# Will this change to a Trainium2 kernel pass its check?

The kernel runs 3 model parts in a row (llama1b, internvit, internlm) on the 8 cores of one Trainium2 chip. It is written with Tile and Bass and kept as a source tree under src/, which a build step joins into one file. The check builds it, runs it in the instruction-level simulator with the race detector on, and compares the outputs with a reference. The source before the change passes.

## The change

~~~diff
--- a/src/common/attention.py
+++ b/src/common/attention.py
@@ -1,19 +1,17 @@
-from src.common.arena import Banks
 from src.common.base import ACT, ALU, BF16, F32, P, X, blocks
 from src.common.flip import flip
 class Attention:
-    def __init__(self, k, prefix, heads, tiles, q, key, v, put, causal):
-        self.kit, self.prefix, self.heads, self.tiles, self.q, self.k, self.v, self.put, self.causal = k, prefix, heads, tiles, q, key, v, put, causal
-    def banks(self, s, wide, flips, av):
-        arena = self.kit.arena
-        self.s, self.flips, self.av = Banks(arena, "s", s[0], s[1], wide), Banks(arena, "pT", *flips), Banks(arena, "av", *av)
-        self.wide = wide * 512
+    def __init__(self, k, prefix, heads, tiles, q, key, v, put, causal, banks):
+        self.kit, self.prefix, self.heads, self.tiles, self.q, self.k, self.v, self.put, self.causal, self.banks = k, prefix, heads, tiles, q, key, v, put, causal, banks
+    def bank(self, item, which, shape, dtype=F32):
+        of = self.banks(item["i"])[which]
+        return self.kit.arena.bank(of[item["n"] % len(of)], shape, dtype, ("s", "pT", "av")[which])
     def keys(self, i):
         return (i + 1) * P if self.causal else self.tiles * P
     def score(self, item):
         kit, i, h = self.kit, item["i"], item["h"]
         nc, mm, c, q, keys = kit.nc, kit.nc.tensor.matmul, kit.consts, self.q(h, i), self.keys(i)
-        s, full = self.s.get([P, self.wide]), keys - P if self.causal else keys
+        s, full = self.bank(item, 0, [P, -(-keys // 512) * 512]), keys - P if self.causal else keys
         for a, n in blocks(full, 512):
             mm(s[:, a : a + n], lhsT=q, rhs=self.k(h, a, a + n), start=True, stop=True)
         if self.causal:
@@ -25,7 +23,7 @@
         nc.scalar.activation(out=item["p"][:], in_=s[:, :keys], func=ACT.Exp, bias=top, accum_out=total)
     def turn(self, item):
         kit, keys = self.kit, self.keys(item["i"])
-        ps = self.flips.get([P, keys], BF16)
+        ps = self.bank(item, 1, [P, keys], BF16)
         for a, _ in blocks(keys, P):
             flip(kit, ps[:, a : a + P], item["p"][:, a : a + P])
         item["pT"] = kit.arena.get(self.prefix + ".pT", [P, keys], BF16)
@@ -41,7 +39,7 @@
         av = item["av"][:].rearrange("p (h e) -> p h e", h=n)
         kit.nc.vector.tensor_tensor(out=item["mix"][:], in0=av, in1=stat[:, 1, :n].unsqueeze(2).to_broadcast([P, n, 64]), op=ALU.mult)
     def finish(self, item):
-        ps = self.flips.get([P, self.heads // 2, P], BF16)
+        ps = self.bank(item, 1, [P, self.heads // 2, P], BF16)
         for a in range(self.heads // 2):
             flip(self.kit, ps[:, a, :], item["mix"][:, 2 * a : 2 * a + 2, :].rearrange("p h e -> p (h e)"))
         self.put(item["i"], ps)
@@ -52,7 +50,7 @@
             if n < len(todo):
                 i, h = todo[n]
                 if h == 0:
-                    shared = dict(stat=self.kit.arena.get(self.prefix + ".stat", [P, 2, 4], F32), av=self.av.get([P, self.heads * 64]))
+                    shared = dict(stat=self.kit.arena.get(self.prefix + ".stat", [P, 2, 4], F32), av=self.bank(dict(i=i, n=i), 2, [P, self.heads * 64]))
                 items.append(dict(i=i, h=h, n=n, **shared))
                 self.score(items[n])
             if 1 <= n <= len(todo):
--- a/src/common/consts.py
+++ b/src/common/consts.py
@@ -10,7 +10,7 @@
 PLAN = [
     ("c.ident", 256, 1, "load", "end"), ("c.mask", 256, 1, "load", "l.attn1"), ("c.perm", 256, 1, "load", "l.attn0"), ("c.small", 64, 8, "load", "end"),
     ("c.bn", 48, 2, "load", "end"), ("c.rows", 256, 1, "load", "l.attn0"), ("c.vecs", 4 * N_ROWS, 1, "load", "end"), ("c.identf", 512, 1, "load", "l.attn0"),
-    ("c.onesf", 512, 1, "load", "l.attn0"), ("c.pair", 512, 1, "load", "l.up0"), ("c.pick", 2 * PICK, 1, "load", "end"), ("c.half", 32, 1, "load", "end"),
+    ("c.onesf", 512, 1, "load", "l.attn0"), ("c.pair", 512, 1, "load", "l.up0"), ("c.pick", 2 * PICK, 1, "load", "end"), ("c.half", 32, 1, "load", "end"), ("c.row", 256, 1, "load", "end"),
 ]
 class Consts:
     def __init__(self, k):
@@ -23,6 +23,9 @@
         make_identity(nc, self.identf[:])
         nc.vector.memset(self.onesf[:], 1.0)
         make_causal_mask(nc, self.mask[:], mask_val=-1e30)
+        self.first_row = arena.get("c.row", [P, P], BF16)
+        nc.vector.memset(self.first_row[:], 0.0)
+        nc.vector.memset(self.first_row[0:1, :], 1.0)
     def fetch_vectors(self, k):
         self.rows, self.at, r = k.arena.get("c.rows", [N_ROWS, P], BF16), {}, 0
         for name, n in ROWS:
--- a/src/common/stream.py
+++ b/src/common/stream.py
@@ -1,9 +1,17 @@
 from src.common.base import BF16, P
+RING = 24
+class Stream:
+    def __init__(self, tc):
+        self.tc, self.n = tc, 0
+        self.sems = [tc.alloc_semaphore(f"weights{i}") for i in range(RING)]
+    def start(self, tile, dst, src):
+        sem, self.n = self.sems[self.n % RING], self.n + 1
+        with self.tc.tile_critical(name=f"load{self.n}", done={(sem, 16): [tile]}):
+            self.tc.nc.sync.dma_start(out=dst, in_=src).then_inc(sem, 16)
 def load(k, s, loads):
     for name, buffer, source, tiles, cols, step in loads:
         w = k.arena.get(buffer, [P, tiles, cols], BF16)
         setattr(s, name, w)
         for f in range(0, tiles, step):
-            src = k.ins[source][f * P : (f + step) * P, :].rearrange("(k p) f -> p k f", p=P)
-            k.nc.sync.dma_start(out=w[:, f : f + step, :], in_=src)
+            k.stream.start(w, w[:, f : f + step, :], k.ins[source][f * P : (f + step) * P, :].rearrange("(k p) f -> p k f", p=P))
 
--- a/src/internvit/attend.py
+++ b/src/internvit/attend.py
@@ -12,19 +12,20 @@
         at += owners * w
     return out
 def start(k, s):
-    nc, arena, half = k.nc, k.arena, lambda h: slice(h * 64, h * 64 + 64)
+    nc, arena = k.nc, k.arena
     s.mixT = [arena.get("v.mixT", [P, CORES, 64], BF16) for _ in range(2)]
     s.mixA = [arena.get("v.mixA", [P, CORES, 64], BF16) for _ in range(2)]
     for mix in s.mixT:
         nc.gpsimd.memset(mix[:], 0.0)
+def run(k, s):
+    nc, half = k.nc, lambda h: slice(h * 64, h * 64 + 64)
     def put(i, ps):
         for at, width, owners, r, row in pieces(i):
             dst = s.mixT[0 if i < 2 else 1][:, r : r + owners, row : row + width]
             nc.scalar.copy(dst, ps[:, 0, at : at + owners * width].rearrange("p (r m) -> p r m", r=owners))
-    s.attention = Attention(k, "v", HEADS, TILES, lambda h, i: s.q[half(h), i * P : (i + 1) * P], lambda h, a, b: s.k[half(h), a:b], lambda h, j: s.v[:, j, half(h)], put, False)
-    s.attention.banks((0, 4), 2, (4, 1), (5, 1))
-def run(s, group):
-    return s.attention.run(range(2) if group == 0 else range(2, TILES))
+    banks = lambda i: ((0, 2), (4,), (5,))
+    q = lambda h, i: s.q[:, i * P : (i + 1) * P]
+    return Attention(k, "v", HEADS, TILES, q, lambda h, a, b: s.k[:, h, a:b], lambda h, j: s.v[:, j, half(h)], put, False, banks).run(range(TILES))
 def send(x, s, group):
     x.scatter((s.mixA[group][:], s.mixT[group][:], "R p S m -> S p R m"))
 
--- a/src/internvit/down.py
+++ b/src/internvit/down.py
@@ -1,4 +1,4 @@
-from src.common.base import ALU, BF16, P
+from src.common.base import ALU, BF16, F32, P
 from src.common.matmul import chain, links
 from src.internvit.config import D, KH, TILES
 ROWS = {1: (0, 0, 32), 2: (0, 32, 64), 3: (1, 64, 128)}
@@ -16,13 +16,15 @@
     return slice(tiles[0] - 1, tiles[-1])
 def send(x, s, tiles):
     x.scatter((s.recv[:, part(tiles), :], s.send[:, part(tiles), :], "R (S i) j f -> S (R i) j f"))
-def total(k, s, base, tiles, banks):
+def total(k, s, tiles, banks):
     nc = k.nc
     half, a, b = ROWS[tiles[0]]
     rows, at = slice(a, b), 64 * half
     for n in range(2):
         ps, cols = banks.get([P, 512]), slice(n * 512, (n + 1) * 512)
-        chain(k, ps[at : at + 64, :], ((k.consts.picker(j % 3), s.recv[:, j - 1, cols]) for j in tiles), at=at)
-        nc.vector.tensor_tensor(out=s.x1[rows, cols], in0=ps[rows, :], in1=s.ls_m[rows, cols], op=ALU.mult)
-        nc.vector.tensor_tensor(out=s.y[rows, cols], in0=s.x1[rows, cols], in1=base[rows, cols], op=ALU.add)
+        pairs = [(k.consts.picker(j % 3), s.recv[:, j - 1, cols]) for j in tiles] + [(k.consts.first_row[:, :64], s.b_down[:, cols])]
+        chain(k, ps[at : at + 64, :], pairs, at=at)
+        t = k.arena.get("v.t", [P, 512], F32)
+        nc.vector.tensor_tensor(out=t[rows, :], in0=ps[rows, :], in1=s.ls_m[rows, cols], op=ALU.mult)
+        nc.vector.tensor_tensor(out=s.y[rows, cols], in0=t[rows, :], in1=s.x1[rows, cols], op=ALU.add)
 
--- a/src/internvit/norm.py
+++ b/src/internvit/norm.py
@@ -1,5 +1,5 @@
 from src.common import norms
-from src.common.base import ALU, BF16, F32, P
+from src.common.base import BF16, P
 from src.common.flip import flip_row, put
 from src.internvit.config import COUNT, D, EPS, KD, OWN, ROW
 def half(group):
@@ -18,11 +18,4 @@
         put(k, hT[:, f, :], ps[:, f, own], vec(gain, f), vec(bias, f), "scalar" if f % 3 == 2 else "vector")
     x.gather((s.hA[group][:], hT[:], "R p k m -> S p k (R m)"))
     yield
-def base(k, buffer, src, bias, scale):
-    out = k.arena.get(buffer, [P, D], F32)
-    for group in range(2):
-        rows = half(group)
-        k.nc.gpsimd.tensor_tensor(out=out[rows, :], in0=bias[rows, :], in1=scale[rows, :], op=ALU.mult)
-        k.nc.gpsimd.tensor_tensor(out=out[rows, :], in0=out[rows, :], in1=src[rows, :], op=ALU.add)
-    return out
 
--- a/src/internvit/oproj.py
+++ b/src/internvit/oproj.py
@@ -4,12 +4,13 @@
 from src.internvit.norm import half
 def start(k, s):
     s.x1 = k.arena.get("v.x1", [P, D], F32)
-def run(k, s, group, base, bank):
+def run(k, s, group, x, bank):
     nc, rows = k.nc, half(group)
     for n in range(2):
         ps, cols = k.arena.bank(bank + n, [P, 512], name="o"), slice(n * 512, (n + 1) * 512)
-        yield from links(k, ps[rows, :], ((s.mixA[group][:, f, :], s.w_o[:, f, cols]) for f in range(KD)), at=64 * group)
+        pairs = [(s.mixA[group][:, f, :], s.w_o[:, f, cols]) for f in range(KD)] + [(k.consts.first_row[:, :64], s.b_o[:, cols])]
+        yield from links(k, ps[rows, :], pairs, at=64 * group)
         nc.vector.tensor_tensor(out=s.x1[rows, cols], in0=ps[rows, :], in1=s.ls_a[rows, cols], op=ALU.mult)
-        nc.vector.tensor_tensor(out=s.x1[rows, cols], in0=s.x1[rows, cols], in1=base[rows, cols], op=ALU.add)
+        nc.vector.tensor_tensor(out=s.x1[rows, cols], in0=s.x1[rows, cols], in1=x[rows, cols], op=ALU.add)
     yield
 
--- a/src/internvit/plan.py
+++ b/src/internvit/plan.py
@@ -2,9 +2,9 @@
 PLAN = [
     ("v.w_q", KD * 256, 1, "l.up1", "v.qkv"), ("v.w_k", KD * 256, 1, "l.up1", "v.qkv"), ("v.w_v", KD * 256, 1, "l.up1", "v.qkv"),
     ("v.w_o", KD * D * 2, 1, "l.up1", "v.oproj"), ("v.w_up", KD * HID * 2, 1, "l.down1", "v.up"), ("v.w_down", KH * D * 2, 1, "l.down1", "v.down"),
-    ("v.rows_a", D * 2, 2, "v.qkv", "v.oproj"), ("v.rows_m", D * 2, 2, "v.attn", "v.down"), ("v.b_v", 256, 1, "l.up1", "v.qkv"), ("v.base_a", D * 4, 1, "v.attn", "v.oproj"), ("v.base_m", D * 4, 1, "v.up", "v.down"),
+    ("v.rows_a", D * 2, 2, "v.qkv", "v.oproj"), ("v.rows_m", D * 2, 2, "v.attn", "v.down"), ("v.b_v", 256, 1, "l.up1", "v.qkv"), ("v.t", 2048, 2, "v.up", "v.down"),
     ("v.h", D * 2, 2, "l.up1", "v.up"), ("v.hT", KD * 96, 2, "l.up1", "v.up"), ("v.hA0", KD * 512, 1, "l.up1", "v.up"), ("v.hA1", KD * 768, 1, "l.up1", "v.up"),
-    ("v.bq", 8, 1, "l.down1", "v.qkv"), ("v.q", N * 2, 1, "l.down1", "v.attn"), ("v.k", N * 2, 1, "l.down1", "v.attn"), ("v.v", TILES * 256, 1, "l.down1", "v.attn"),
+    ("v.bq", 8, 1, "l.down1", "v.qkv"), ("v.q", N * 2, 1, "l.down1", "v.attn"), ("v.k", N * 4, 1, "l.down1", "v.attn"), ("v.v", TILES * 256, 1, "l.down1", "v.attn"),
     ("v.p", N * 2, 3, "v.attn", "v.attn"), ("v.pT", N * 2, 3, "v.attn", "v.attn"), ("v.stat", 32, 4, "v.attn", "v.attn"), ("v.mix", 256, 2, "v.attn", "v.attn"),
     ("v.mixT", 8 * 128, 2, "v.attn", "v.oproj"), ("v.mixA", 8 * 128, 2, "v.attn", "v.oproj"),
     ("v.x1", D * 4, 1, "v.attn", "v.down"), ("v.hid", KH * N * 2, 1, "v.up", "v.down"),
--- a/src/internvit/qkv.py
+++ b/src/internvit/qkv.py
@@ -3,17 +3,24 @@
 from src.internvit.config import COUNT, FIRST, GROUP_TILES, KD, N, TILES
 def start(k, s):
     arena = k.arena
-    s.q, s.k, s.v = arena.get("v.q", [P, N], BF16), arena.get("v.k", [P, N], BF16), arena.get("v.v", [P, TILES, P], BF16)
+    s.q, s.k, s.v = arena.get("v.q", [P, N], BF16), arena.get("v.k", [P, 2, N], BF16), arena.get("v.v", [P, TILES, P], BF16)
+    for h in range(2):
+        k.nc.gpsimd.memset(s.k[64 - 64 * h : 128 - 64 * h, h, :], 0.0)
     s.b_q = arena.get("v.bq", [P, 1], F32)
     k.nc.vector.tensor_scalar(out=s.b_q[:], in0=k.consts.vec("internvit_b_q"), scalar1=0.125, scalar2=None, op0=ALU.mult)
 def run(k, s, group, banks):
     nc, h, first, count = k.nc, s.hA[group], FIRST[group], COUNT[group]
-    for dst, w, scale, bias in ((s.q, s.w_q, 0.125, s.b_q[:]), (s.k, s.w_k, 1.0, k.consts.vec("internvit_b_k"))):
+    cols, every = slice(first, first + count), slice(0, P)
+    for dsts, w, scale, bias in (
+        ([(every, s.q[:, cols])], s.w_q, 0.125, s.b_q),
+        ([(rows, s.k[rows, h, cols]) for h, rows in enumerate((slice(0, 64), slice(64, P)))], s.w_k, 1.0, k.consts.vec("internvit_b_k")),
+    ):
         ps = banks.get([P, count])
         yield from links(k, ps[:], ((w[:, f, :], h[:, f, :]) for f in range(KD)))
-        nc.scalar.activation(out=dst[:, first : first + count], in_=ps[:], func=ACT.Identity, scale=scale, bias=bias)
+        for rows, dst in dsts:
+            nc.scalar.activation(out=dst, in_=ps[rows, :], func=ACT.Identity, scale=scale, bias=bias[rows, :])
     for t in range(GROUP_TILES[group]):
         ps = banks.get([P, P])
-        yield from links(k, ps[:], ((h[:, f, t * P : (t + 1) * P], s.w_v[:, f, :]) for f in range(KD)))
-        nc.vector.tensor_tensor(out=s.v[:, first // P + t, :], in0=ps[:], in1=s.b_v[:], op=ALU.add)
+        yield from links(k, ps[:], [(h[:, f, t * P : (t + 1) * P], s.w_v[:, f, :]) for f in range(KD)] + [(k.consts.first_row[:], s.b_v[:])])
+        nc.vector.tensor_copy(s.v[:, first // P + t, :], ps[:])
 
--- a/src/llama1b/attend.py
+++ b/src/llama1b/attend.py
@@ -3,24 +3,20 @@
 from src.common.base import BF16, CORES, P
 from src.llama1b.config import HALF, HEADS, TILES
 def start(k, s):
-    nc, arena, half = k.nc, k.arena, lambda h: slice(h % 2 * 64, h % 2 * 64 + 64)
+    nc, arena = k.nc, k.arena
     s.mixT = [arena.get("l.mixT", [P, 2, HALF], BF16) for _ in range(2)]
     s.mixO = [arena.get("l.mixO", [P, 2, CORES, owners.FOLD], BF16) for _ in range(2)]
     for mix in s.mixO:
         nc.gpsimd.memset(mix[:, :, :, owners.OWN :], 0.0)
+def run(k, s):
+    nc = k.nc
     def put(i, ps):
         dst = owners.tile_view(s.mixT[i // 3][:], 3)
         for a in range(2):
             nc.scalar.copy(dst[:, a, i % 3], ps[:, a, :].rearrange("p (r i) -> p r i", i=owners.RUN))
-    s.attention = Attention(
-        k, "l", HEADS, TILES, lambda h, i: s.q[i // 3][half(h), h // 2, i % 3 * P : (i % 3 + 1) * P], lambda h, a, b: s.k[half(h), a:b], lambda h, j: s.v[:, j, :], put, True
-    )
-def run(s, half):
-    if half == 0:
-        s.attention.banks((0, 2), 1, (2, 2), (4, 1))
-    else:
-        s.attention.banks((0, 4), 2, (4, 1), (5, 1))
-    return s.attention.run(range(3 * half, 3 * half + 3))
+    banks = lambda i: ((0, 2), (1, 3), (4,)) if i < 4 else ((0, 2), (4,), (5,))
+    q = lambda h, i: s.q[i // 3][:, h // 2, i % 3 * P : (i % 3 + 1) * P]
+    return Attention(k, "l", HEADS, TILES, q, lambda h, a, b: s.k[:, h % 2, a:b], lambda h, j: s.v[:, j, :], put, True, banks).run(range(TILES))
 def dst(s, half):
     return s.mixO[half][:, :, :, : owners.OWN]
 def send(x, s, half):
--- a/src/llama1b/load.py
+++ b/src/llama1b/load.py
@@ -7,13 +7,15 @@
     nc, arena = k.nc, k.arena
     s.x = [arena.get("l.x", [P, D], BF16) for _ in range(TILES)]
     for t in range(3):
-        nc.sync.dma_start(out=s.x[t][:], in_=k.ins["llama1b_x"][t * P : (t + 1) * P, :])
+        fetch_tile(k, s, t)
     raw, s.g_a = arena.get("l.g_raw", [P, KD], BF16), arena.get("l.g_a", [P, KD], F32)
     nc.scalar.dma_start(out=raw[:], in_=k.ins["llama1b_g_a"].rearrange("(p k) -> p k", k=KD))
     nc.vector.tensor_copy(s.g_a[:], raw[:])
 def fetch_rest(k, s):
     for t in range(3, TILES):
-        k.nc.sync.dma_start(out=s.x[t][:], in_=k.ins["llama1b_x"][t * P : (t + 1) * P, :])
+        fetch_tile(k, s, t)
+def fetch_tile(k, s, t):
+    k.stream.start(s.x[t], s.x[t][:], k.ins["llama1b_x"][t * P : (t + 1) * P, :])
 def run(k, s):
     nc, arena = k.nc, k.arena
     banks, s.r = Banks(arena, "flip", 0, 5), arena.get("l.r", [P, 2, 8], F32)
--- a/src/llama1b/plan.py
+++ b/src/llama1b/plan.py
@@ -7,7 +7,7 @@
     ("l.xT0", KD * HALF * 2, 1, "load", "l.qkv"), ("l.xT1", KD * HALF * 2, 1, "load", "l.attn0"), ("l.diag", 512, 2, "load", "l.attn0"),
     ("l.trig", TILES * 64, 2, "load", "load"), ("l.trig4", TILES * 256, 2, "load", "load"), ("l.trigT", T * 2, 2, "load", "l.attn0"), ("l.trigR", HALF * 4, 2, "load", "l.attn0"),
     ("l.qb", HALF * 2, 2, "l.qkv", "l.attn0"), ("l.rot", HALF * 4, 4, "l.qkv", "l.attn0"),
-    ("l.q", 2 * HALF * 2, 2, "l.qkv", "l.attn1"), ("l.k", T * 2, 1, "l.qkv", "l.attn1"), ("l.v", TILES * 128, 1, "l.qkv", "l.attn1"),
+    ("l.q", 2 * HALF * 2, 2, "l.qkv", "l.attn1"), ("l.k", T * 4, 1, "l.qkv", "l.attn1"), ("l.v", TILES * 128, 1, "l.qkv", "l.attn1"),
     ("l.p", T * 2, 3, "l.attn0", "l.attn1"), ("l.pT", T * 2, 3, "l.attn0", "l.attn1"), ("l.stat", 32, 4, "l.attn0", "l.attn1"), ("l.mix", 512, 2, "l.attn0", "l.attn1"),
     ("l.mixT", 2 * HALF * 2, 2, "l.attn0", "l.attn1"), ("l.mixO", 2 * 8 * 64 * 2, 2, "l.attn0", "l.up0"), ("l.res", WIDE * 2, 2, "l.attn0", "l.up0"),
     ("l.x1", WIDE * 4, 2, "l.attn1", "v.oproj"), ("l.g_m", WIDE * 2, 2, "l.attn0", "l.up0"), ("l.h", WIDE * 2, 1, "l.attn1", "l.up0"), ("l.hT", KD * 48 * 2, 2, "l.attn1", "l.up0"),
--- a/src/llama1b/qkv.py
+++ b/src/llama1b/qkv.py
@@ -6,14 +6,17 @@
 def start(k, s):
     arena = k.arena
     s.q = [arena.get("l.q", [P, 2, HALF], BF16) for _ in range(2)]
-    s.k, s.v = arena.get("l.k", [P, T], BF16), arena.get("l.v", [P, TILES, 64], BF16)
+    s.k, s.v = arena.get("l.k", [P, 2, T], BF16), arena.get("l.v", [P, TILES, 64], BF16)
+    for h in range(2):
+        k.nc.gpsimd.memset(s.k[64 - 64 * h : 128 - 64 * h, h, :], 0.0)
     s.w_kk = arena.get("l.w_kk", [P, KD, 2, 64], BF16)
     k.nc.vector.tensor_copy(s.w_kk[:], s.w_k[:].unsqueeze(2).to_broadcast([P, KD, 2, 64]))
 def run(k, s, c, banks):
     nc, acc, swaps = k.nc, Banks(k.arena, "qkv", banks, 2), Banks(k.arena, "swap", banks + 2, 1)
     tables = rope.scaled(k, s, c)
-    parts = [(s.k[:, c * HALF : (c + 1) * HALF], lambda f: s.w_kk[:, f].rearrange("p a e -> p (a e)"), 1.0)]
-    parts += [(s.q[c][:, a, :], lambda f, a=a: s.w_q[:, f, a * P : (a + 1) * P], 0.125) for a in range(2)]
+    heads = [slice(0, 64), slice(64, P)]
+    parts = [([(rows, s.k[rows, h, c * HALF : (c + 1) * HALF]) for h, rows in enumerate(heads)], lambda f: s.w_kk[:, f].rearrange("p a e -> p (a e)"), 1.0)]
+    parts += [([(slice(0, P), s.q[c][:, a, :])], lambda f, a=a: s.w_q[:, f, a * P : (a + 1) * P], 0.125) for a in range(2)]
     open_turn = None
     for dst, w, scale in parts:
         ps = acc.get([P, HALF])
--- a/src/llama1b/rope.py
+++ b/src/llama1b/rope.py
@@ -5,7 +5,7 @@
     s.trig_raw = []
     for name in ("llama1b_cos", "llama1b_sin"):
         raw = k.arena.get("l.trig", [P, TILES, 32], BF16)
-        k.nc.scalar.dma_start(out=raw[:], in_=k.ins[name].rearrange("(t p) e -> p t e", p=P))
+        k.nc.scalar.dma_start(out=raw[:], in_=k.ins[name].rearrange("(p t) e -> p t e", t=TILES))
         s.trig_raw.append(raw)
 def tables(k, s):
     nc, arena, s.trig = k.nc, k.arena, []
@@ -15,7 +15,7 @@
         ps, flat = arena.bank(5 + n, [P, T], BF16, "trig"), arena.get("l.trigT", [P, T], BF16)
         for t in range(TILES):
             flip(k, ps[:, t * P : (t + 1) * P], four[:, t].rearrange("p a e -> p (a e)"))
-        nc.vector.tensor_copy(flat[:], ps[:])
+        nc.vector.tensor_copy(flat[:].rearrange("p (c t) -> p t c", t=TILES), ps[:].rearrange("p (t c) -> p t c", t=TILES))
         s.trig.append(flat)
     s.perm = arena.get("c.perm", [P, P], BF16)
     ident, view = (x[:].rearrange("p (h s e) -> p h s e", h=2, s=2) for x in (k.consts.ident, s.perm))
@@ -38,10 +38,11 @@
     k.nc.scalar.mul(flat[:], src, scale)
     k.nc.tensor.matmul(ps, lhsT=s.perm[:], rhs=flat[:], start=True, stop=True)
     return flat
-def turn(k, tables, dst, flat, ps):
+def turn(k, tables, dsts, flat, ps):
     (cos, sin), shape = tables, [P, HALF]
     a, b = k.arena.get("l.rot", shape, F32), k.arena.get("l.rot", shape, F32)
     k.nc.vector.tensor_tensor(out=a[:], in0=flat[:], in1=cos[:], op=ALU.mult)
     k.nc.vector.tensor_tensor(out=b[:], in0=ps, in1=sin[:], op=ALU.mult)
-    k.nc.vector.tensor_tensor(out=dst, in0=a[:], in1=b[:], op=ALU.add)
+    for rows, dst in dsts:
+        k.nc.vector.tensor_tensor(out=dst, in0=a[rows, :], in1=b[rows, :], op=ALU.add)
 
--- a/src/llama1b/weights.py
+++ b/src/llama1b/weights.py
@@ -4,7 +4,7 @@
 def qkv(k, s):
     for name, cols in (("w_k", 64), ("w_q", COLS), ("w_v", 64)):
         w = k.arena.get("l." + name, [P, KD, cols], BF16)
-        k.nc.sync.dma_start(out=w[:], in_=k.ins["llama1b_" + name].rearrange("(p k) f -> p k f", k=KD))
+        k.stream.start(w, w[:], k.ins["llama1b_" + name].rearrange("(p k) f -> p k f", k=KD))
         setattr(s, name, w)
 def o_and_up(k, s):
     stream.load(k, s, [("w_o", "l.w_o", "llama1b_w_o", KD, D, 2), ("w_gate", "l.w_gate", "llama1b_w_gate", KD, HID, 4), ("w_up", "l.w_up", "llama1b_w_up", KD, HID, 4)])
--- a/src/schedule.py
+++ b/src/schedule.py
@@ -5,6 +5,7 @@
 from src.common.arena import Arena, Banks
 from src.common.base import BF16, P
 from src.common.exchange import opened
+from src.common.stream import Stream
 from src.common.order import advance, drain, weave
 from src.internlm import down as m_down
 from src.internlm import norm as m_norm
@@ -23,7 +24,7 @@
 from src.llama1b import attend, down, load, oproj, plan, qkv, rope, up, weights
 from src.llama1b.config import WIDE, place
 ORDER = "load l.qkv l.attn0 l.attn1 l.up0 l.down0 l.up1 l.down1 v.qkv v.attn v.oproj v.up v.down m.up m.down end".split()
-IN_ORDER = {mybir.EngineType.PE, mybir.EngineType.Activation, mybir.EngineType.DVE, mybir.EngineType.Pool}
+IN_ORDER = {mybir.EngineType.PE, mybir.EngineType.Activation, mybir.EngineType.DVE, mybir.EngineType.Pool, mybir.EngineType.SP}
 def llama_attention(k, s):
     enter, s.hA, s.hid, s.x1, s.recv, s.send = k.arena.enter, [], [], [], {}, {}
     load.fetch(k, s)
@@ -40,15 +41,16 @@
     enter("l.attn0")
     weights.o_and_up(k, s)
     oproj.residual(k, s)
+    k.consts.vectors(k, 3)
     attend.start(k, s)
-    k.consts.vectors(k, 3)
+    attention = attend.run(k, s)
     with opened(k, [attend.dst(s, 0)]) as x:
-        weave(attend.run(s, 0), qkv.run(k, s, 1, 5), 6)
+        weave(attention, qkv.run(k, s, 1, 5), 8, 0, 12)
+        enter("l.attn1")
+        advance(attention, 3)
         attend.send(x, s, 0)
-    enter("l.attn1")
-    attention = attend.run(s, 1)
     with opened(k, oproj.landing(k, s, 0), 4) as x:
-        weave(attention, oproj.run(k, s, 0, x, 6), 4, 2, 11)
+        weave(attention, oproj.run(k, s, 0, x, 6), 5, 3, 11)
     with opened(k, [attend.dst(s, 1)]) as x:
         drain(attention)
         attend.send(x, s, 1)
@@ -101,13 +103,12 @@
     v_weights.rows(k, v, "v.rows_m", ("b_down", "ls_m"))
     v_attend.start(k, v)
     v_oproj.start(k, v)
-    base = v_norm.base(k, "v.base_a", x0, v.b_o, v.ls_a)
+    attention = v_attend.run(k, v)
     with opened(k, [v.mixA[0][:]]) as x:
-        drain(v_attend.run(v, 0))
+        advance(attention, 7)
         v_attend.send(x, v, 0)
-    attention = v_attend.run(v, 1)
     with opened(k, v_norm.landing(k, v, 0)) as x:
-        weave(attention, v_oproj.run(k, v, 0, base, 6), 3, 3, 9)
+        weave(attention, v_oproj.run(k, v, 0, x0, 6), 6, 3, 6)
         drain(v_norm.run(k, v, 0, v.x1, "internvit_g_m", "internvit_b_m", 6, x))
     with opened(k, [v.mixA[1][:]]) as x:
         drain(attention)
@@ -116,13 +117,12 @@
     m_weights.down(k, m)
     for half in range(2):
         down.total(k, s, half, 1, Banks(k.arena, "total", 0, 2))
-    drain(v_oproj.run(k, v, 1, base, 6))
+    drain(v_oproj.run(k, v, 1, x0, 6))
 def internvit_mlp(k, s, v, m):
     enter = k.arena.enter
     enter("v.up")
     v.hid = k.arena.get("v.hid", [P, KH, N], BF16)
     v_down.start(k, v)
-    base = v_norm.base(k, "v.base_m", v.x1, v.b_down, v.ls_m)
     banks, sums = Banks(k.arena, "up", 0, 4), Banks(k.arena, "sum", 4, 2)
     with opened(k, v_norm.landing(k, v, 1)) as x:
         weave(v_up.run(k, v, 0, banks), v_norm.run(k, v, 1, v.x1, "internvit_g_m", "internvit_b_m", 6, x), 0.15)
@@ -131,34 +131,34 @@
         v_down.send(x, v, [1])
     drain(v_up.run(k, v, 1, banks))
     with opened(k, m_norm.landing(k, m)) as x:
-        v_down.total(k, v, base, [1], sums)
+        v_down.total(k, v, [1], sums)
         weave(v_down.share(k, v, [2, 3, 4, 5], banks), m_norm.rows(k, m, v.y[:32, :], 6, x), 0.2)
     enter("v.down")
     m_norm.gain(k, m)
     with opened(k, [v.recv[:, 1:5, :]]) as x:
         v_down.send(x, v, [2, 3, 4, 5])
-    return base, sums
-def finish(k, s, v, m, base, sums):
+    return sums
+def finish(k, s, v, m, sums):
     y0, y1 = collect.Collector(k, "y0_whole", k.outs[0]), collect.Collector(k, "y1_whole", k.outs[1])
     y0.send([(s.y[b], place(h, b) * 64, 3 * h, 3, slice(b * WIDE, (b + 1) * WIDE)) for b in range(2) for h in range(2)])
-    y0.store()
-    v_down.total(k, v, base, [2], sums)
-    v_down.total(k, v, base, [3, 4, 5], sums)
+    v_down.total(k, v, [2], sums)
+    v_down.total(k, v, [3, 4, 5], sums)
     y1.send([(v.y, 16, 0, 2, slice(0, 1024)), (v.y, 64, 2, 3, slice(0, 1024))])
-    y1.store()
     k.arena.enter("m.up")
     drain(m_up.run(k, m))
+    y0.store()
+    y1.store()
     m_down.residual(k, m, y1.whole)
     k.arena.enter("m.down")
     m_down.run(k, m)
 def run(tc, ins, outs):
     with ExitStack() as stack:
-        k = SimpleNamespace(tc=tc, nc=tc.nc, ins=ins, outs=outs, exchanges=0)
+        k = SimpleNamespace(tc=tc, nc=tc.nc, ins=ins, outs=outs, exchanges=0, stream=Stream(tc))
         k.arena = Arena(tc, stack, consts.PLAN + plan.PLAN + v_plan.PLAN + m_plan.PLAN, ORDER)
         stack.enter_context(tc.manual_schedule(engines=IN_ORDER))
         s, v, m = SimpleNamespace(), SimpleNamespace(hA={}), SimpleNamespace()
         llama_attention(k, s)
         llama_mlp(k, s, v, m)
         internvit_attention(k, s, v, m)
-        finish(k, s, v, m, *internvit_mlp(k, s, v, m))
+        finish(k, s, v, m, internvit_mlp(k, s, v, m))
 
~~~

## Review

The diff replaces Attention.banks with a per-item bank function and lets attention generators run across phases. The pipeline of src/common/attention.py uses these banks. In which order do score, turn and finish take banks and tiles, and how many items are open at once?

~~~text
$ cat -n src/common/attention.py | sed -n '1,75p'
1	from src.common.arena import Banks
2	from src.common.base import ACT, ALU, BF16, F32, P, X, blocks
3	from src.common.flip import flip
4	class Attention:
5	    def __init__(self, k, prefix, heads, tiles, q, key, v, put, causal):
6	        self.kit, self.prefix, self.heads, self.tiles, self.q, self.k, self.v, self.put, self.causal = k, prefix, heads, tiles, q, key, v, put, causal
7	    def banks(self, s, wide, flips, av):
8	        arena = self.kit.arena
9	        self.s, self.flips, self.av = Banks(arena, "s", s[0], s[1], wide), Banks(arena, "pT", *flips), Banks(arena, "av", *av)
10	        self.wide = wide * 512
11	    def keys(self, i):
12	        return (i + 1) * P if self.causal else self.tiles * P
13	    def score(self, item):
14	        kit, i, h = self.kit, item["i"], item["h"]
15	        nc, mm, c, q, keys = kit.nc, kit.nc.tensor.matmul, kit.consts, self.q(h, i), self.keys(i)
16	        s, full = self.s.get([P, self.wide]), keys - P if self.causal else keys
17	        for a, n in blocks(full, 512):
18	            mm(s[:, a : a + n], lhsT=q, rhs=self.k(h, a, a + n), start=True, stop=True)
19	        if self.causal:
20	            mm(s[:, full:keys], lhsT=q, rhs=self.k(h, full, keys), start=True, stop=False)
21	            mm(s[:, full:keys], lhsT=c.ident[:], rhs=c.mask[:], start=False, stop=True)
22	        top, total = item["stat"][:, 0, h : h + 1], item["stat"][:, 1, h : h + 1]
23	        nc.vector.tensor_reduce(out=top, in_=s[:, :keys], op=ALU.max, axis=X, negate=True)
24	        item["p"] = kit.arena.get(self.prefix + ".p", [P, keys], BF16)
25	        nc.scalar.activation(out=item["p"][:], in_=s[:, :keys], func=ACT.Exp, bias=top, accum_out=total)
26	    def turn(self, item):
27	        kit, keys = self.kit, self.keys(item["i"])
28	        ps = self.flips.get([P, keys], BF16)
29	        for a, _ in blocks(keys, P):
30	            flip(kit, ps[:, a : a + P], item["p"][:, a : a + P])
31	        item["pT"] = kit.arena.get(self.prefix + ".pT", [P, keys], BF16)
32	        (kit.nc.scalar.copy if item["n"] % 5 == 4 else kit.nc.vector.tensor_copy)(item["pT"][:], ps[:])
33	    def product(self, item):
34	        h, n = item["h"], self.keys(item["i"]) // P
35	        for j in range(n):
36	            self.kit.nc.tensor.matmul(item["av"][:, h * 64 : h * 64 + 64], lhsT=item["pT"][:, j * P : (j + 1) * P], rhs=self.v(h, j), start=j == 0, stop=j == n - 1)
37	    def divide(self, item):
38	        kit, n, stat = self.kit, self.heads, item["stat"]
39	        kit.nc.vector.reciprocal(stat[:, 1, :n], stat[:, 1, :n])
40	        item["mix"] = kit.arena.get(self.prefix + ".mix", [P, n, 64], BF16)
41	        av = item["av"][:].rearrange("p (h e) -> p h e", h=n)
42	        kit.nc.vector.tensor_tensor(out=item["mix"][:], in0=av, in1=stat[:, 1, :n].unsqueeze(2).to_broadcast([P, n, 64]), op=ALU.mult)
43	    def finish(self, item):
44	        ps = self.flips.get([P, self.heads // 2, P], BF16)
45	        for a in range(self.heads // 2):
46	            flip(self.kit, ps[:, a, :], item["mix"][:, 2 * a : 2 * a + 2, :].rearrange("p h e -> p (h e)"))
47	        self.put(item["i"], ps)
48	    def run(self, tiles):
49	        todo, items = [(i, h) for i in tiles for h in range(self.heads)], []
50	        last = lambda n: 0 <= n < len(todo) and todo[n][1] == self.heads - 1
51	        for n in range(len(todo) + 4):
52	            if n < len(todo):
53	                i, h = todo[n]
54	                if h == 0:
55	                    shared = dict(stat=self.kit.arena.get(self.prefix + ".stat", [P, 2, 4], F32), av=self.av.get([P, self.heads * 64]))
56	                items.append(dict(i=i, h=h, n=n, **shared))
57	                self.score(items[n])
58	            if 1 <= n <= len(todo):
59	                self.turn(items[n - 1])
60	            if 2 <= n < len(todo) + 2:
61	                self.product(items[n - 2])
62	            if last(n - 2):
63	                self.divide(items[n - 2])
64	            if last(n - 3):
65	                self.finish(items[n - 3])
66	            yield
~~~

Each step runs score(n), turn(n-1), product(n-2), so an av tile is still open while the next tile's items turn (src/common/attention.py:51-66). Banks change at i=4. How does arena.bank of src.common.arena place a tile?

~~~text
$ cat -n src/common/arena.py | sed -n '1,75p'
1	from random import Random
2	from src.common.base import F32, size_of
3	LIMIT = 207 * 1024
4	ALIGN = 64
5	BANK = 2048
6	def up(n):
7	    return -(-n // ALIGN) * ALIGN
8	def fit(rows, at):
9	    placed, where, top = [], {}, 0
10	    for name, size, copies, first, last in rows:
11	        total, a, b = up(size) * copies, at[first], at[last]
12	        offset = 0
13	        for lo, hi in sorted((o, o + n) for o, n, c, d in placed if not (d < a or b < c)):
14	            if offset + total <= lo:
15	                break
16	            offset = max(offset, hi)
17	        placed.append((offset, total, a, b))
18	        where[name] = (offset, up(size), copies)
19	        top = max(top, offset + total)
20	    return where, top
21	def pack(rows, order):
22	    at = {stage: i for i, stage in enumerate(order)}
23	    dice = Random(1)
24	    for n in range(2000):
25	        key = lambda r: -up(r[1]) * r[2] * (1 if n == 0 else dice.uniform(0.4, 1) * (1 + n % 3 * (at[r[4]] - at[r[3]])))
26	        where, top = fit(sorted(rows, key=key), at)
27	        if top <= LIMIT:
28	            return where
29	    live = {s: sum(up(r[1]) * r[2] for r in rows if at[r[3]] <= at[s] <= at[r[4]]) for s in order}
30	    raise AssertionError(f"the buffers do not fit; bytes live in each stage: {live}")
31	class Arena:
32	    def __init__(self, tc, stack, rows, order):
33	        self.where, self.order, self.now = pack(rows, order), order, 0
34	        self.life = {name: (order.index(first), order.index(last)) for name, _, _, first, last in rows}
35	        self.sbuf = stack.enter_context(tc.sbuf_pool(name="arena", bufs=1))
36	        self.psum = stack.enter_context(tc.psum_pool(name="banks", bufs=1))
37	        self.turn = {}
38	    def enter(self, stage):
39	        self.now = self.order.index(stage)
40	    def get(self, name, shape, dtype):
41	        first, last = self.life[name]
42	        assert first <= self.now <= last, f"{name} in stage {self.order[self.now]}"
43	        offset, size, copies = self.where[name]
44	        n = self.turn[name] = self.turn.get(name, -1) + 1
45	        free = size_of(dtype)
46	        for d in shape[1:]:
47	            free *= d
48	        assert free <= size, f"{name}: {free} > {size} bytes"
49	        return self.sbuf.tile(list(shape), dtype, offset=offset + n % copies * size, name=name.replace(".", "_"))
50	    def bank(self, first, shape, dtype=F32, name="bank"):
51	        return self.psum.tile(list(shape), dtype, offset=first * BANK, name=name)
52	class Banks:
53	    def __init__(self, arena, name, first, count, width=1):
54	        self.arena, self.name, self.width = arena, name, width
55	        self.starts, self.n = list(range(first, first + count, width)), 0
56	    def get(self, shape, dtype=F32):
57	        start = self.starts[self.n % len(self.starts)]
58	        self.n += 1
59	        return self.arena.bank(start, shape, dtype, self.name)
~~~

Arena.bank puts every tile at an explicit offset of first times 2048 bytes with no own ordering (src/common/arena.py:50-51). With banks (1,3) and av (4,) below i=4 and pT (4,), av (5,) above, turn of item 16 takes bank 4 while av of tile 3 may be open. Where does the library treat an offset that overlaps a live tile?

~~~text
$ grep -rnE 'offset.*(overlap|tile)|overlap.*(tile|offset)|release.*overlap|def tile\(' lib/concourse
(library or docs, not printed)
~~~

The arena lines left to the library what happens when a tile is asked for at occupied bytes, since Arena.bank only forwards the offset. Do the pages on Tile describe a wait, a release or an error for a tile placed at an offset that a live tile holds?

~~~text
$ grep -rnE 'offset=|overlap|deadlock|manual_schedule|released? ' docs
(library or docs, not printed)
~~~

The page on Tile, docs/trainium-docs/programming-models/02-tile.md at lines 29-65, says that tiles with offsets may overlap and that Tile adds waits for a first write. Against which users does a first write wait?

~~~text
$ cat -n docs/trainium-docs/programming-models/02-tile.md | sed -n '26,100p'
(library or docs, not printed)
~~~

The Tile page (02-tile.md:48, 62) says that a tile's first write waits for the last use of tiles written earlier on its bytes, and that one instruction reading a tile and writing another on the same bytes ends the compile as a deadlock. Bank 4 is thus decided by item counts. What are HEADS and TILES of llama1b and internvit, and where is weave defined?

~~~text
$ grep -rnE 'HEADS|TILES *=|TILES,|^def (weave|advance|drain)|^T *=|^T, |^N *=|^N, ' src
src/internvit/down.py:6:    s.send, s.recv = (k.arena.get("v." + n, [P, TILES, D], BF16) for n in ("send", "recv"))
src/internvit/config.py:4:TILES = 5
src/internvit/config.py:5:N = TILES * 128
src/internvit/config.py:6:FIRST, COUNT, GROUP_TILES = (0, 256), (256, 384), (2, 3)
src/internvit/config.py:9:HEADS = 2
src/internvit/up.py:4:from src.internvit.config import COUNT, FIRST, GROUP_TILES, KD, KH
src/internvit/attend.py:3:from src.internvit.config import FIRST, HEADS, OWN, ROW, TILES
src/internvit/attend.py:24:    s.attention = Attention(k, "v", HEADS, TILES, lambda h, i: s.q[half(h), i * P : (i + 1) * P], lambda h, a, b: s.k[half(h), a:b], lambda h, j: s.v[:, j, half(h)], put, False)
src/internvit/qkv.py:3:from src.internvit.config import COUNT, FIRST, GROUP_TILES, KD, N, TILES
src/internvit/qkv.py:6:    s.q, s.k, s.v = arena.get("v.q", [P, N], BF16), arena.get("v.k", [P, N], BF16), arena.get("v.v", [P, TILES, P], BF16)
src/internlm/config.py:3:N, D = 96, 2048
src/common/owners.py:3:HALF_TILES = 3
src/common/order.py:1:def drain(*stages):
src/common/order.py:5:def advance(stage, steps):
src/common/order.py:8:def weave(main, side, rate, skip=0, steps=10**6):
src/llama1b/config.py:3:T, D = 768, 2048
src/llama1b/config.py:4:TILES = T // 128
src/llama1b/config.py:6:HEADS = 4
src/llama1b/rope.py:7:        raw = k.arena.get("l.trig", [P, TILES, 32], BF16)
src/llama1b/rope.py:13:        four = arena.get("l.trig4", [P, TILES, 4, 32], BF16)
src/llama1b/rope.py:14:        nc.vector.tensor_copy(four[:], raw[:].unsqueeze(2).to_broadcast([P, TILES, 4, 32]))
src/llama1b/plan.py:1:from src.llama1b.config import COLS, D, HALF, HID, KD, KH, T, TILES, WIDE
src/llama1b/attend.py:4:from src.llama1b.config import HALF, HEADS, TILES
src/llama1b/attend.py:16:        k, "l", HEADS, TILES, lambda h, i: s.q[i // 3][half(h), h // 2, i % 3 * P : (i % 3 + 1) * P], lambda h, a, b: s.k[half(h), a:b], lambda h, j: s.v[:, j, :], put, True
src/llama1b/qkv.py:9:    s.k, s.v = arena.get("l.k", [P, T], BF16), arena.get("l.v", [P, TILES, 64], BF16)
src/llama1b/oproj.py:6:from src.llama1b.config import D, EPS, HALF, KD, PARTS, TILES, WIDE, place
~~~

The diff's schedule hunk weaves attention with qkv, passing the numbers 8, 0 and 12 to weave of src/common/order.py. How many steps does each side take before the other, and is the second generator drained before the stage changes to l.attn1?

~~~text
$ cat -n src/common/order.py | sed -n '1,50p'
1	def drain(*stages):
2	    for stage in stages:
3	        for _ in stage:
4	            pass
5	def advance(stage, steps):
6	    for _ in range(steps):
7	        next(stage, None)
8	def weave(main, side, rate, skip=0, steps=10**6):
9	    due = 0.0
10	    for n in range(steps):
11	        if next(main, main) is main:
12	            break
13	        due += rate if n >= skip else 0
14	        while due >= 1:
15	            due -= 1
16	            next(side, None)
17	    drain(side)
~~~

The Tile page left open whether engine order is program order here. The diff puts SP in IN_ORDER and reorders llama_attention in src/schedule.py. In which order do the phases call attention, qkv and oproj, and which banks does each of them name?

~~~text
$ cat -n src/schedule.py | sed -n '24,84p'
24	from src.llama1b.config import WIDE, place
25	ORDER = "load l.qkv l.attn0 l.attn1 l.up0 l.down0 l.up1 l.down1 v.qkv v.attn v.oproj v.up v.down m.up m.down end".split()
26	IN_ORDER = {mybir.EngineType.PE, mybir.EngineType.Activation, mybir.EngineType.DVE, mybir.EngineType.Pool}
27	def llama_attention(k, s):
28	    enter, s.hA, s.hid, s.x1, s.recv, s.send = k.arena.enter, [], [], [], {}, {}
29	    load.fetch(k, s)
30	    weights.qkv(k, s)
31	    load.fetch_rest(k, s)
32	    rope.fetch(k, s)
33	    k.consts = consts.Consts(k)
34	    k.consts.fetch_vectors(k)
35	    drain(load.run(k, s))
36	    rope.tables(k, s)
37	    enter("l.qkv")
38	    qkv.start(k, s)
39	    drain(qkv.run(k, s, 0, 0))
40	    enter("l.attn0")
41	    weights.o_and_up(k, s)
42	    oproj.residual(k, s)
43	    attend.start(k, s)
44	    k.consts.vectors(k, 3)
45	    with opened(k, [attend.dst(s, 0)]) as x:
46	        weave(attend.run(s, 0), qkv.run(k, s, 1, 5), 6)
47	        attend.send(x, s, 0)
48	    enter("l.attn1")
49	    attention = attend.run(s, 1)
50	    with opened(k, oproj.landing(k, s, 0), 4) as x:
51	        weave(attention, oproj.run(k, s, 0, x, 6), 4, 2, 11)
52	    with opened(k, [attend.dst(s, 1)]) as x:
53	        drain(attention)
54	        attend.send(x, s, 1)
55	def llama_mlp(k, s, v, m):
56	    enter = k.arena.enter
57	    enter("l.up0")
58	    ups = up.run(k, s, 0)
59	    with opened(k, oproj.landing(k, s, 1), 4) as x:
60	        o = oproj.run(k, s, 1, x, 6)
61	        advance(o, 32)
62	        weave(ups, o, 0.1, 0, 60)
63	    enter("l.down0")
64	    weights.down(k, s)
65	    with opened(k, down.landing(k, s, 0, 0)) as x:
66	        drain(ups, down.share(k, s, 0, 0, Banks(k.arena, "y", 0, 4)))
67	        down.send(x, s, 0, 0)
68	    enter("l.up1")
69	    v_weights.attention(k, v)
70	    v_weights.b_v(k, v)
71	    s.y = [k.arena.get("l.y", [P, WIDE], BF16) for _ in range(2)]
72	    ups = up.run(k, s, 1)
73	    advance(ups, 80)
74	    with opened(k, v_norm.landing(k, v, 0)) as x:
75	        down.total(k, s, 0, 0, Banks(k.arena, "total", 6, 2))
76	        weave(ups, v_norm.run(k, v, 0, s.y[0], "internvit_g_a", "internvit_b_a", 6, x), 0.1, 0, 60)
77	    drain(ups)
78	    enter("l.down1")
79	    v_weights.mlp(k, v)
80	    m_weights.up(k, m)
81	    v_qkv.start(k, v)
82	    banks = Banks(k.arena, "y", 0, 4)
83	    with opened(k, down.landing(k, s, 1, 0)) as x:
84	        drain(down.share(k, s, 1, 0, banks))
~~~

HEADS is 4 and TILES 6 for llama, so i=4 starts at n=16; weave takes 12 steps, the diff advances 3, then weave takes 11, which covers n=15 to 25. Among remaining hazards are the order rule, repeated waits at 16 on a ring of 24 semaphores, and SP order. How do the docs describe manual_schedule, done= and the deadlock check?

~~~text
$ grep -rnE 'manual_schedule|done=|Deadlock|tile_critical\(' docs/trainium-docs/programming-models/02-tile.md
(library or docs, not printed)
~~~

The manual_schedule of src/schedule.py, with engines=IN_ORDER, puts llama attention steps in plain program order. The diff's Stream passes done={(sem, 16): [tile]} to tc.tile_critical. What does tile_critical in the library say of a semaphore used again with the same count?

~~~text
$ grep -rnE 'done\b.*(sem|dict|:)|def tile_critical|def manual_schedule|Deadlock|program order' lib/concourse/tile.py
(library or docs, not printed)
~~~

In 02-tile.md, line 206 makes a slot freed only by a later instruction of the same listed engine a compile-time deadlock, and line 147 counts done values from the section's entry. The tile.py grep found no definition of tile_critical. Does the build stop at bank 4 when llama attention passes from i=3 to i=4?

## Verdict

1. The change makes llama attention one generator. Its (s, pT, av) banks go from ((0,2),(1,3),(4,)) for i<4 to ((0,2),(4,),(5,)) from i=4.
2. Before, schedule.py:46 finished the first generator before line 49 made the second; bank 4 went from av to pT only between generators.
3. HEADS is 4 and TILES 6 (config.py:4-6). Tile i=3 is n=12 to 15; its av is taken in bank 4 at n=12 and first written by product(12) at n=14. At n=17, attention.py:57-63 runs score(17), turn(16), product(15), divide(15). turn(16) has i=4, so its flips write bank 4 while av of i=3 still awaits product(15) on PE and its divide.
4. arena.py:50-51 only passes on the offset. Tile makes a first write wait for the last use of earlier tiles there (02-tile.md:48). PE is in IN_ORDER, so the flips precede product(15): they wait for divide(15), which needs product(15) behind them. 02-tile.md:206 asks for a written order that is able to run; this one is not. The steps taken by weave, advance and weave (12, 3, 11; order.py:5-17) include n=17, so nothing avoids it.
5. Closed: done values count from section entry (02-tile.md:147), so 16 may repeat. Bank 5 is free of qkv by n=16, since weave drains qkv after 12 steps.
6. Open, weighed lower: whether the arena packs with larger l.k, v.k, c.row; leftover ring increments; SP order around the stores; rope permutation.

Forecast: deadlock.

## The check

~~~text
tile_stack_llama1b_internvit_internlm.py: 39 modules, 1106 lines
E   concourse.bass_interp.DeadlockException: Deadlock detected!
E   Tile l_w_down_1558 (needed by I-4367, InstRemoteWaitInc from src/common/stream.py:9) is waiting for a slot of tag 'offset=65536 bytes=32768 bufs=1 align_bytes=32' of pool 'arena' (bufs=1); live tiles on the bytes of that tag's free slots: l_w_o_545.
E   Tile pT_1085 (needed by I-1086, InstMatmult from src/common/flip.py:4) is waiting for a slot of tag 'offset=8192 bytes=2048 bufs=1 align_bytes=32' of pool 'banks' (bufs=1); all of that tag's slots are held by av_971.
E   If the tiles on a line above must be live at the same time, raise bufs= for their tag or give some of them another tag.
E   If tiles on the same bytes must be live at the same time, give one of them other bytes, for example with offset= or a larger ring window.
Core 0 deadlocked waiting for tile slot l_w_down_1558 (space=SB, bytes=4194304, tag=Some("offset=65536 bytes=32768 bufs=1 align_bytes=32_arena_95")) in I-4367
Core 0 deadlocked waiting for tile slot pT_1085 (space=PSUM, bytes=262144, tag=Some("offset=8192 bytes=2048 bufs=1 align_bytes=32_banks_98")) in I-1086
(cores stuck: [0]; every core's waits and its program are in check.log)
1 failed
~~~

## Finding the cause

The check confirmed the forecast collision: pT_1085 waits for the slot at offset 8192, held by av_971. The line on l_w_down_1558 and l_w_o_545 does not show whether it is a second cause or follows from the first. Does the build order the whole kernel once pT and av exchange banks 4 and 5 from i=4 on?

The message names pT_1085, wanted by a matmul of flip.py:4, and av_971, which holds offset 8192, that is bank 4 at 2048 bytes a bank. The changed banks lambda in src/llama1b/attend.py sets it off: av of i<4 and pT of i>=4 both name bank 4. At n=17, attention.py:57-63 issues turn(16), whose tile is i=4, before product(15) and divide(15), which end av of i=3. PE keeps the written order, so the flips wait for a divide that needs a matmul behind them. With pT in bank 5 and av in bank 4 from i=4, turn(16) finds bank 5 free of attention tiles, and product(16) writes bank 4 at n=18, after divide(15) at n=17. The slot of l_w_o_545 is likely held because its readers stand behind this stop.

~~~diff
--- a/src/llama1b/attend.py
+++ b/src/llama1b/attend.py
@@ -14,7 +14,7 @@
         dst = owners.tile_view(s.mixT[i // 3][:], 3)
         for a in range(2):
             nc.scalar.copy(dst[:, a, i % 3], ps[:, a, :].rearrange("p (r i) -> p r i", i=owners.RUN))
-    banks = lambda i: ((0, 2), (1, 3), (4,)) if i < 4 else ((0, 2), (4,), (5,))
+    banks = lambda i: ((0, 2), (1, 3), (4,)) if i < 4 else ((0, 2), (5,), (4,))
     q = lambda h, i: s.q[i // 3][:, h // 2, i % 3 * P : (i % 3 + 1) * P]
     return Attention(k, "l", HEADS, TILES, q, lambda h, a, b: s.k[:, h % 2, a:b], lambda h, j: s.v[:, j, :], put, True, banks).run(range(TILES))
 def dst(s, half):
~~~

The cycle on bank 4 should go away and the build likely completes. The check likely passes; the main doubt is the wait of l_w_down_1558 for l_w_o_545, which would remain if it has a cause of its own on the SP queue.

~~~text
tile_stack_llama1b_internvit_internlm.py: 39 modules, 1106 lines
Relative error of output 0 in the simulator: 4.107e-03
Relative error of output 1 in the simulator: 5.170e-03
Relative error of output 2 in the simulator: 6.528e-03
1 passed
~~~

## Why

The new banks lambda in src/llama1b/attend.py gave bank 4 to av for i<4 and to pT for i>=4, inside one generator. At n=17, Attention.run writes turn(16), of tile i=4, before product(15) and divide(15), which still use av of i=3. PE is in IN_ORDER, so the flips waited for a divide that needed a matmul behind them; the build stopped with pT_1085 waiting for the slot held by av_971. Swapping banks 4 and 5 for i>=4, the one edit, made the check pass. The l_w_down_1558 line vanished too; the runs do not isolate how it arose.

The build failed with flips into bank 4 written before the last product and divide of the av tile there; it held where the first generator ended before pT took bank 4, and where pT took bank 5.

Read before the verdict: src/common/attention.py:1-75, src/common/arena.py:1-75, docs/trainium-docs/programming-models/02-tile.md:26-100, src/common/order.py:1-50, src/schedule.py:24-84.
